# Will this change to a Trainium2 kernel pass its check?

The kernel runs 3 model parts in a row (electra, cnx2, lstm) on the 8 cores of one Trainium2 chip. It is written with Tile and Bass and kept as a source tree under src/, which a build step joins into one file. The check builds it, runs it in the instruction-level simulator with the race detector on, and compares the outputs with a reference. The source before the change passes.

## The change

~~~diff
--- a/src/cnx2/layer.py
+++ b/src/cnx2/layer.py
@@ -16,13 +16,13 @@
         prepare.fold_up(env, s, b)
         if b == 0:
             prepare.diagonals(env, s, 1, 0, 2)
-        load(2 if b == 0 else 1, h_mail[1])
+        load(2 if b == 0 else 5, h_mail[1])
         if b == 1:
             s.need(env.nc.gpsimd, "c_hall1")
             leave.share(env, s)
         ffn.up(env, s, b)
         response.share(env, s, b, z_mail)
-        load(2 if b == 0 else 6, z_mail)
+        load(2 if b == 0 else 4, z_mail)
         if b == 0:
             prepare.diagonals(env, s, 1, 2, 4)
         response.scale(env, s)
--- a/src/lstm/layer.py
+++ b/src/lstm/layer.py
@@ -15,11 +15,11 @@
 TAIL = ["2.project", "2.share_x", "1.up12", "1.down", "heat 4", "2.stats", "x 1.share_parts", "2.turn", "2.up", "2.down",
         "2.share_parts", "1.total", "1.share_out", "heat 5", "2.total", "2.share_out"]
 SENDS = ("share_x", "share_parts", "share_out")
-LOADS = (4, 3, 2, 2, 1, 1, 1)
+LOADS = (3, 2, 2, 1, 1)
 def run(env, s, loads):
     mails = {n: Mail(env, f"l_{n}") for n in ("x", "p0", "p1", "o0", "o1", "o2")}
     posts, rec = [Post(env, s, g, mails["x"], mails[f"p{g % 2}"], mails[f"o{g}"]) for g in range(3)], Recurrence(env, s)
-    env.stream.issue(s, [loads.pop(0) for _ in range(5)], gate=s.board["y1all1"][0])
+    env.stream.issue(s, [loads.pop(0) for _ in range(6)], gate=s.board["y1all1"][0])
     tables.warm(env, s, Act.Sigmoid)
     rows.gather(env, s)
     for i in range(STEPS):
--- a/src/schedule.py
+++ b/src/schedule.py
@@ -19,24 +19,21 @@
     exchange.hello(env, s)
     env.read_core_index("pool")
     env.stream.issue_pool(s, eloads.rows(env), columns.loads(env, "e_stage", eloads.vectors(env)), cloads.small(env, 0), cloads.small(env, 1), lloads.state(env))
-    down = eloads.third(env)
     env.stream.hold(env.nc.sync, "e_wv")
-    issue(s, eloads.second(env) + down[0:1])
+    issue(s, eloads.second(env) + eloads.third(env))
     env.read_core_index("sp")
-    wide, thin = lloads.w_in(env), lloads.w_back(env)
-    issue(s, eloads.residual(env) + thin[0:12])
+    issue(s, eloads.residual(env) + cloads.weights(env, 0) + cloads.weights(env, 1) + lloads.w_back(env)[0:36] + lloads.initial(env))
     qkv.run(env, s)
     attend.run(env, s)
     rows.between(env, s)
-    issue(s, down[1:] + cloads.weights(env, 0) + thin[24:] + lloads.initial(env), gate=s.board["e_mixR"][0])
     marks = rows.mix_out(env, s)
-    env.stream.issue_pool(s, lloads.w_back(env, "pool")[12:24])
+    env.stream.issue_pool(s, lloads.w_back(env, "pool")[36:])
     hid = ffn.up(env, s, marks)
     cprep.cols(env, s, 1, (2, 0))
     prepare.initial(env, s, (2, 1))
     cprep.diagonals(env, s, 0, 3, 7)
     leave.turn(env, s, ffn.down(env, s, hid))
-    return cloads.weights(env, 1) + wide + lloads.mlp_small(env) + lloads.mlp(env)
+    return lloads.w_in(env) + lloads.mlp_small(env) + lloads.mlp(env)
 def run(env):
     place(env.arena)
     constants.identity(env)
~~~

## Review

The change moves many loads from a gated issue after rows.between to the ungated start of src/schedule.py. This read asks what the unchanged schedule issues, in which order, and what is passed on to later layers.

~~~text
$ cat -n src/schedule.py | sed -n '1,75p'
1	from src.cnx2 import layer as cnx2
2	from src.cnx2 import loads as cloads
3	from src.cnx2 import prepare as cprep
4	from src.common import columns, constants, exchange
5	from src.common.lines import section
6	from src.common.map import place
7	from src.electra import attend, ffn, leave, qkv, rows
8	from src.electra import loads as eloads
9	from src.lstm import layer as lstm
10	from src.lstm import loads as lloads
11	from src.lstm import prepare
12	from src.lstm import rows as lrows
13	def electra(env, s):
14	    issue = env.stream.issue
15	    x, small = eloads.first(env)
16	    issue(s, x)
17	    issue(s, small, queue=env.nc.scalar)
18	    constants.build(env, s, 3072)
19	    exchange.hello(env, s)
20	    env.read_core_index("pool")
21	    env.stream.issue_pool(s, eloads.rows(env), columns.loads(env, "e_stage", eloads.vectors(env)), cloads.small(env, 0), cloads.small(env, 1), lloads.state(env))
22	    down = eloads.third(env)
23	    env.stream.hold(env.nc.sync, "e_wv")
24	    issue(s, eloads.second(env) + down[0:1])
25	    env.read_core_index("sp")
26	    wide, thin = lloads.w_in(env), lloads.w_back(env)
27	    issue(s, eloads.residual(env) + thin[0:12])
28	    qkv.run(env, s)
29	    attend.run(env, s)
30	    rows.between(env, s)
31	    issue(s, down[1:] + cloads.weights(env, 0) + thin[24:] + lloads.initial(env), gate=s.board["e_mixR"][0])
32	    marks = rows.mix_out(env, s)
33	    env.stream.issue_pool(s, lloads.w_back(env, "pool")[12:24])
34	    hid = ffn.up(env, s, marks)
35	    cprep.cols(env, s, 1, (2, 0))
36	    prepare.initial(env, s, (2, 1))
37	    cprep.diagonals(env, s, 0, 3, 7)
38	    leave.turn(env, s, ffn.down(env, s, hid))
39	    return cloads.weights(env, 1) + wide + lloads.mlp_small(env) + lloads.mlp(env)
40	def run(env):
41	    place(env.arena)
42	    constants.identity(env)
43	    with section(env, "main") as s:
44	        left = electra(env, s)
45	        cnx2.run(env, s, left)
46	        posts = lstm.run(env, s, left)
47	        banks = [b[:] for b in env.arena.banks]
48	        for line in (s.pe, s.act, s.dve):
49	            s.done(line, line.n, *banks)
50	    leave.store(env)
51	    lrows.store(env)
52	    for p in posts:
53	        p.store()
~~~

The schedule places tiles through place from src/common/map.py, imported at line 6. This read asks how it stacks the lists of the tiles that the early loads fill.

~~~text
$ cat -n src/common/map.py | sed -n '1,80p'
1	from src.cnx2 import plan as cnx2
2	from src.common import constants
3	from src.common.arena import TOTAL
4	from src.electra import plan as electra
5	from src.lstm import plan as lstm
6	def place(a):
7	    small = a.stack(0, constants.PLAN + cnx2.CONSTS + cnx2.SHARED + lstm.CONSTS)
8	    weights = a.stack(small, electra.WEIGHTS)
9	    assert a.stack(small, lstm.MLP + lstm.POST_ROWS) <= weights
10	    kept = a.stack(weights, electra.KEPT + cnx2.MAIL + cnx2.KEPT)
11	    state = a.stack(kept, lstm.STATE)
12	    bridge = a.stack(state, electra.CONSTS + electra.BRIDGE)
13	    work = max(a.stack(bridge, electra.FRONT), a.stack(bridge, electra.BACK), a.stack(state, cnx2.WORK))
14	    cweights = a.stack(work, cnx2.WEIGHTS)
15	    assert a.stack(work, lstm.POST) <= cweights
16	    end = a.stack(cweights, lstm.RECUR + lstm.STORED)
17	    assert end <= TOTAL
~~~

src/common/map.py lines 8 to 9 stack the lstm MLP and POST_ROWS over the electra WEIGHTS, and lines 13 to 16 put cnx2 WEIGHTS and lstm RECUR above work. The gated issue at src/schedule.py line 31 took lists from the lstm loads. This read asks how many loads w_back, w_in, initial, mlp_small and mlp return and which tiles they fill.

~~~text
$ cat -n src/lstm/loads.py | sed -n '1,50p'
1	from concourse import bass
2	from src.common import columns
3	from src.common.stream import Load
4	from src.lstm.config import BATCH, CT, SLOTS, UNITS, V
5	def state(env):
6	    a, ins, u0 = env.arena, env.ins, env.pid["pool"] * UNITS
7	    return [Load("l_h0", a["l_h0"][:], ins["lstm_h0"]),
8	            *[Load("l_c0", a["l_c0"][BATCH * j:BATCH * j + BATCH, :], ins["lstm_c0"][:, bass.ds(u0 + V * j, V)]) for j in range(CT)]]
9	def initial(env):
10	    a, b_in = env.arena, env.ins["lstm_b_in"].rearrange("(g u) -> g u", g=4)[:, bass.ds(env.pid["sp"] * UNITS, UNITS)]
11	    return [Load("l_bin", a["l_bin"][:], b_in.partition_broadcast(128))]
12	def w_in(env):
13	    src = env.ins["lstm_w_in"].rearrange("(k p) (g u) -> p k g u", p=128, g=4)[:, :, :, bass.ds(env.pid["sp"] * UNITS, UNITS)]
14	    return [Load("l_win", env.arena["l_win"][:, 6 * h:6 * h + 6, g, :], src[:, 6 * h:6 * h + 6, g, :]) for g in range(4) for h in range(2)]
15	def w_back(env, queue="sp"):
16	    src = env.ins["lstm_w_back"].rearrange("(r s q) (g u) -> s g r q u", r=8, s=SLOTS, q=16, g=4)[:, :, :, :, bass.ds(env.pid[queue] * UNITS, UNITS)]
17	    return [Load("l_wback", env.arena["l_wback"][:, s, g, :], src[s, g]) for s in range(SLOTS) for g in range(4)]
18	def mlp_small(env):
19	    a, ins = env.arena, env.ins
20	    out = columns.loads(env, "l_stage", [ins[f"lstm_{n}"] for n in ("g_m", "b_m", "b_mup")])
21	    out += [Load("l_bo", a["l_bo"][:], ins["lstm_b_o"].partition_broadcast(128)), Load("l_bmd", a["l_bmd"][:], ins["lstm_b_mdown"].partition_broadcast(128))]
22	    return out
23	def mlp(env):
24	    a, ins = env.arena, env.ins
25	    wo = ins["lstm_w_o"].rearrange("(r s q) c -> s r q c", r=8, s=SLOTS, q=16)
26	    out = [Load("l_wo", a["l_wo"][:, s, :], wo[s]) for s in range(SLOTS)]
27	    up = ins["lstm_w_mup"].rearrange("(k p) c -> p k c", p=128)
28	    out += [Load("l_wmup", a["l_wmup"][:, 3 * h:3 * h + 3, :], up[:, 3 * h:3 * h + 3, :]) for h in range(4)]
29	    down = ins["lstm_w_mdown"].rearrange("(m p) c -> p m c", p=128)
30	    return out + [Load("l_wmdown", a["l_wmdown"][:, m, :], down[:, m, :]) for m in range(3)]
~~~

src/lstm/loads.py shows l_bin as one load, l_win as eight, l_wback as 4 times SLOTS, and the MLP list partly sized by SLOTS. The stacks in src/common/map.py lines 7 to 16 take their lists from the lstm plan among others. This read asks which lists hold l_wback, l_bin and the MLP tiles.

~~~text
$ cat -n src/lstm/plan.py | sed -n '1,60p'
1	from src.common.arena import BF16, F32
2	from src.lstm.config import BATCH, CT, H, MID, ROWS, SLOTS, STEPS, UNITS, V
3	RECUR = [("l_win", (128, SLOTS, 4, UNITS), BF16), ("l_wback", (128, SLOTS, 4, UNITS), BF16)]
4	MLP = [("l_wmup", (128, SLOTS, MID), BF16), ("l_wmdown", (128, 3, H), BF16), ("l_wo", (128, SLOTS, UNITS), BF16)]
5	CONSTS = [
6	    ("l_bin", (128, 4, UNITS), BF16), ("l_bo", (128, UNITS), BF16), ("l_bmd", (128, UNITS), BF16), ("l_stage", (27, 128), BF16),
7	    ("l_col", (128, 27), F32), ("l_colb", (128, 27), BF16), ("l_bmup", (128, 3), F32),
8	]
9	STATE = [
10	    ("l_h0", (BATCH, H), BF16), ("l_h0p", (BATCH, H), BF16), ("l_c0", (128, V), BF16), ("l_hT", (128, STEPS + 1, SLOTS * BATCH), BF16),
11	    ("l_if", (128, 2, 2 * V), F32), ("l_o", (128, 2, V), F32), ("l_gc", (128, 2 * V), F32), ("l_m", (128, 2 * V), F32), ("l_tc", (128, V), F32),
12	    ("l_h", (128, V), BF16), ("l_hs", (V, 2, 128), BF16),
13	]
14	POST_ROWS = [
15	    ("l_y1r", (128, 3, 768), BF16), ("l_tr", (128, SLOTS, ROWS), BF16), ("l_xall", (128, 2, 8, UNITS), BF16), ("l_nT", (128, 2, SLOTS, ROWS), BF16),
16	]
17	POST = [
18	    ("l_xres", (128, 2, UNITS), F32), ("l_xo", (128, 3, UNITS), F32), ("l_xs", (128, UNITS), BF16),
19	    ("l_st", (128, 6), F32), ("l_stall", (128, 2, 8, 6), F32), ("l_mv", (128, 2, 8), F32), ("l_nx", (128, H), BF16),
20	    ("l_hid", (128, 3, ROWS), BF16), ("l_psend", (128, H), BF16), ("l_precv", (128, 3, 8, UNITS), BF16),
21	    ("l_own", (128, UNITS), BF16), ("l_out2", (128, 8, UNITS), BF16),
22	]
23	STORED = [(f"l_out{g}", (128, 8, UNITS), BF16) for g in range(2)]
~~~

The electra plan gives WEIGHTS, FRONT, BACK and BRIDGE to the stacks of src/common/map.py lines 8 to 13. This read asks in which list e_wdown lies and what shares its place.

~~~text
$ cat -n src/electra/plan.py | sed -n '1,60p'
1	from src.common.arena import BF16, F32
2	from src.electra.config import D, E, HEADS, KEEP
3	WEIGHTS = [
4	    ("e_wqk", (128, 4, 128), BF16), ("e_wv", (128, 4, 64), BF16), ("e_wo", (64, HEADS, D), BF16),
5	    ("e_wup", (128, 4, 2048), BF16), ("e_wdown", (128, 16, D), BF16),
6	    ("e_brow", (128, 2048), BF16),
7	]
8	CONSTS = [
9	    ("e_bqk", (128, 1), BF16), ("e_bqk32", (128, 1), F32), ("e_bv", (64, 1), BF16), ("e_bv32", (64, 1), F32),
10	    ("e_vec", (KEEP, 6, D), BF16),
11	    ("e_res", (KEEP, D), BF16), ("e_stage", (16, 128), BF16), ("col_a", (128, 16), F32),
12	]
13	BRIDGE = [
14	    ("e_mixT", (64, 648), BF16), ("e_mixR", (64, HEADS, KEEP), BF16), ("e_x1", (KEEP, D), F32), ("e_bias", (KEEP, D), F32), ("e_mv", (KEEP, 8), F32),
15	]
16	FRONT = [
17	    ("e_x", (128, 5, D), BF16), ("e_xT", (128, 4, 640), BF16), ("e_qT", (64, 640), BF16), ("e_kT", (64, 640), BF16),
18	    ("e_v", (128, 5, E), BF16), ("e_p", (128, 2, 640), BF16), ("e_pT", (128, 2, 5, 128), BF16), ("e_max", (128, 8), F32), ("e_sum", (128, 8), F32),
19	]
20	BACK = [
21	    ("e_t", (KEEP, D), F32), ("e_stats", (KEEP, 24), F32), ("e_nx", (KEEP, D), BF16),
22	    ("e_nT", (128, 4, KEEP), BF16), ("e_hid", (128, 16, KEEP), BF16),
23	]
24	KEPT = [("e_y0", (KEEP, D), BF16), ("e_y0all", (KEEP, HEADS, D), BF16)]
~~~

The plans show e_wdown in electra WEIGHTS, which map.py line 9 later gives to the lstm POST_ROWS. This read asks where in the lstm layer LOADS is consumed and what the gate y1all1 precedes.

~~~text
$ cat -n src/lstm/layer.py | sed -n '1,80p'
1	from concourse import mybir
2	from src.common import tables
3	from src.common.exchange import Mail
4	from src.common.heat import heat
5	from src.lstm import prepare, rows
6	from src.lstm.config import GROUP, SLOTS, STEPS
7	from src.lstm.post import Post
8	from src.lstm.recur import Recurrence
9	Act = mybir.ActivationFunctionType
10	PLAN = {
11	    4: ["0.project"], 5: ["0.share_x", "0.stats"], 6: ["0.turn"], 7: ["0.up01"], 8: ["0.up2", "1.project"], 9: ["1.share_x", "0.down", "1.stats"],
12	    10: ["0.share_parts", "1.turn", "0.total"], 11: ["0.share_out", "1.up0"],
13	}
14	HEATS = (4, 4, 4, 4, 3, 4, 3, 2, 2, 2, 3)
15	TAIL = ["2.project", "2.share_x", "1.up12", "1.down", "heat 4", "2.stats", "x 1.share_parts", "2.turn", "2.up", "2.down",
16	        "2.share_parts", "1.total", "1.share_out", "heat 5", "2.total", "2.share_out"]
17	SENDS = ("share_x", "share_parts", "share_out")
18	LOADS = (4, 3, 2, 2, 1, 1, 1)
19	def run(env, s, loads):
20	    mails = {n: Mail(env, f"l_{n}") for n in ("x", "p0", "p1", "o0", "o1", "o2")}
21	    posts, rec = [Post(env, s, g, mails["x"], mails[f"p{g % 2}"], mails[f"o{g}"]) for g in range(3)], Recurrence(env, s)
22	    env.stream.issue(s, [loads.pop(0) for _ in range(5)], gate=s.board["y1all1"][0])
23	    tables.warm(env, s, Act.Sigmoid)
24	    rows.gather(env, s)
25	    for i in range(STEPS):
26	        step(env, s, rec, posts, i)
27	        if i < len(LOADS):
28	            env.stream.issue(s, [loads.pop(0) for _ in range(min(LOADS[i], len(loads)))], gate=(rec.mails[i % 2].arrived, rec.arrived[i + 1]))
29	        if i == 8:
30	            rec.mails[0].arrived.hold(env.nc.sync, rec.arrived[9])
31	    assert not loads
32	    rec.close()
33	    rec.mails[(STEPS - 1) % 2].arrived.hold(env.nc.vector, rec.arrived[STEPS])
34	    posts[2].keep(STEPS - 1)
35	    tables.warm(env, s, Act.Sqrt)
36	    for name in TAIL:
37	        if name.startswith("heat"):
38	            heat(env, s.take((3, 1)), int(name[5:]))
39	        elif name.startswith("x "):
40	            s.need(env.nc.gpsimd, "xall2")
41	            stage(posts, name[2:])
42	        else:
43	            stage(posts, name)
44	    return posts
45	def stage(posts, name):
46	    g, what = name.split(".")
47	    getattr(posts[int(g)], what)()
48	def step(env, s, rec, posts, i):
49	    nc, names = env.nc, PLAN.get(i, [])
50	    if i == 0:
51	        env.stream.hold(nc.tensor, "l_bin", "l_win", "l_wback")
52	        s.need(nc.tensor, "part", "l_start")
53	        rec.bias(0)
54	        rec.gates_h(0, stop=False)
55	        s.need(nc.tensor, "y1t_first0")
56	        rec.gates_x(0, (0, 1, 2, 6, 7, 8))
57	        s.need(nc.tensor, "y1t_first1")
58	        rec.ready = s.pe(rec.gates_x(0, (3, 4, 5, 9, 10, 11), stop=True))
59	        s.need(nc.tensor, "y1t")
60	    else:
61	        rec.gates_h(i)
62	        for e in (nc.vector, nc.gpsimd):
63	            rec.mails[(i - 1) % 2].arrived.hold(e, rec.arrived[i])
64	        posts[(i - 1) // GROUP].keep(i - 1)
65	    for name in names:
66	        if name.split(".")[1] in SENDS:
67	            stage(posts, name)
68	    rec.cell(i)
69	    if i + 1 < STEPS:
70	        rec.bias(i + 1)
71	        rec.gates_x(i + 1, range(0, 8))
72	    rec.share(i)
73	    if i + 1 < STEPS:
74	        rec.gates_x(i + 1, range(8, SLOTS))
75	    if i + 1 < STEPS:
76	        heat(env, s.take((3, 0)), HEATS[i])
77	    for name in names:
78	        if name.split(".")[1] not in SENDS:
79	            stage(posts, name)
80	    if i in (0, 1, 2):
~~~

src/lstm/layer.py line 31 asserts that no load is left, line 28 gates each LOADS step on a mail arrival, and line 51 holds the tensor engine for l_bin, l_win and l_wback. The change also alters how many loads two points of the cnx2 layer take in block 1. This read asks in which order the load points, shares and waits stand there, and what load does with its gate.

~~~text
$ cat -n src/cnx2/layer.py | sed -n '1,60p'
1	from src.cnx2 import conv, ffn, finish, prepare, response
2	from src.common.exchange import Mail
3	from src.electra import leave
4	def run(env, s, loads):
5	    h_mail, y_mail = ([Mail(env, f"c_{n}{h}") for h in range(2)] for n in "hy")
6	    z_mail = Mail(env, "c_z")
7	    def load(n, mail):
8	        env.stream.issue(s, [loads.pop(0) for _ in range(min(n, len(loads)))], gate=(mail.arrived, mail.arrived.n))
9	    s.meet(env.nc.scalar, env.nc.vector)
10	    for b in range(2):
11	        conv.norm(env, s, conv.conv(env, s, b, lambda k: k % 4 if b == 0 else k))
12	        conv.share(env, s, h_mail)
13	        if b == 0:
14	            finish.enter(env, s)
15	        finish.residual(env, s, b)
16	        prepare.fold_up(env, s, b)
17	        if b == 0:
18	            prepare.diagonals(env, s, 1, 0, 2)
19	        load(2 if b == 0 else 1, h_mail[1])
20	        if b == 1:
21	            s.need(env.nc.gpsimd, "c_hall1")
22	            leave.share(env, s)
23	        ffn.up(env, s, b)
24	        response.share(env, s, b, z_mail)
25	        load(2 if b == 0 else 6, z_mail)
26	        if b == 0:
27	            prepare.diagonals(env, s, 1, 2, 4)
28	        response.scale(env, s)
29	        ffn.down(env, s, b, y_mail)
30	        if b == 0:
31	            prepare.diagonals(env, s, 1, 4, 7)
32	        finish.add(env, s, b == 1)
33	        load(4 if b == 0 else 0, y_mail[1])
34	    for h in range(2):
35	        s.need(env.nc.gpsimd, f"c_y1{h}")
36	        m = h_mail[h].send(env, env.arena["y1all"][:, h, :, :], env.arena["c_y1"][:, h, :], "repeat", "R p f -> S p R f")
37	        s.note(f"y1all{h}", (h_mail[h].arrived, m))
38	        h_mail[h].close(s, [f"c_hall{h}", "y1all"], [f"c_h{h}", "c_y1"])
39	        y_mail[h].close(s, ["c_recv"], ["c_send"])
40	    z_mail.close(s, ["c_sizes"], ["c_ssq"])
~~~

src/cnx2/layer.py shows load points of 2, 2 and 4 in block 0 and of 1, 6 and 0 in block 1; the diff turns the 1 into 5 and the 6 into 4. The list handed on by src/schedule.py line 39 must be empty at src/lstm/layer.py line 31, so its length counts. The count of the list left over rests also on columns.loads, used by mlp_small with three vectors. This read asks how many loads it returns.

~~~text
$ cat -n src/common/columns.py | sed -n '1,30p'
1	from src.common.arena import BF16
2	from src.common.stream import Load
3	def loads(env, stage, vectors):
4	    row, out = 0, []
5	    for v in vectors:
6	        n = v.shape[0] // 128
7	        out.append(Load(stage, env.arena[stage][row:row + n, :], v.rearrange("(n c) -> n c", c=128)))
8	        row += n
9	    return out
10	def turn(env, s, stage, rows, bank, f32, bf16=None):
11	    nc, a = env.nc, env.arena
12	    ps = s.take(bank).bitcast(BF16)[:, 0:rows]
13	    env.stream.hold(nc.tensor, stage)
14	    m = s.pe(nc.tensor.transpose(ps, a[stage][0:rows, :], a["ident"][0:rows, 0:rows]))
15	    s.pe.hold(nc.vector, m)
16	    for name in (f32, bf16) if bf16 else (f32,):
17	        m = s.dve(nc.vector.tensor_copy(out=a[name][:, 0:rows], in_=ps))
18	        s.note(name, (s.dve, m))
19	    s.give(bank, s.dve, m)
20	    s.done(s.pe, s.pe.n, stage, "ident", a.banks[bank[0]][:])
21	    s.done(s.dve, m, f32, *([bf16] if bf16 else []), a.banks[bank[0]][:])
22	    s.dve.hold(nc.vector, m)
~~~

The z_mail gate of block 1 now precedes four l_wo loads over bytes of electra WEIGHTS. This read asks which engine sends z_mail and what that send waits for.

~~~text
$ cat -n src/cnx2/response.py | sed -n '1,50p'
1	from concourse import mybir
2	from concourse.alu_op_type import AluOpType as Op
3	from src.cnx2.config import COL, GRN_EPS, MT
4	from src.common import tables
5	from src.common.heat import heat
6	Act = mybir.ActivationFunctionType
7	def share(env, s, b, mail):
8	    nc, a = env.nc, env.arena
9	    s.need(nc.gpsimd, "c_ssq")
10	    s.note("c_sizes", (mail.arrived, mail.send(env, a["c_sizes"][:], a["c_ssq"][:, 0:MT], "repeat", "R p f -> S p R f")))
11	    tables.warm(env, s, Act.Sqrt)
12	    s.need(nc.scalar, "c_ssq", "tiny")
13	    m = s.act(nc.scalar.activation(a["c_size"][:], a["c_ssq"][:, 0:MT], Act.Sqrt, bias=a["tiny"][:]))
14	    s.act.hold(nc.gpsimd, m)
15	    gs = s.pool(nc.gpsimd.tensor_tensor(out=a["c_gs"][:, 0:MT], in0=a["c_size"][:], in1=a[f"c_col{b}"][:, COL["grn"]:COL["grn"] + MT], op=Op.mult))
16	    s.note("c_gs", (s.pool, gs))
17	    s.done(s.act, m, "c_size", "c_ssq", "tiny")
18	    s.done(s.pool, gs, "c_gs", "c_size", f"c_col{b}")
19	def scale(env, s):
20	    nc, a, pe, act, dve = env.nc, env.arena, s.pe, s.act, s.dve
21	    bank, den, sc, hid = s.take((3, 1)), a["c_den"], a["c_scale"], a["c_hid"]
22	    dve.hold(nc.tensor, dve.n)
23	    heat(env, bank, 6)
24	    s.need(nc.scalar, "c_sizes")
25	    m = act(nc.scalar.activation(a["c_sizes"][:], a["c_sizes"][:], Act.Sqrt, bias=a["tiny"][:]))
26	    act.hold(nc.tensor, m)
27	    m = pe(nc.tensor.matmul(bank[:, 0:24], lhsT=a["mean32"][:], rhs=a["c_sizes"][:].rearrange("p r m -> p (r m)"), start=True, stop=True))
28	    heat(env, s.take((0, 0)), 3)
29	    pe.hold(nc.vector, m)
30	    m = dve(nc.vector.tensor_scalar(out=a["c_junk2"][:], in0=bank[:, 0:24], scalar1=1.0, scalar2=GRN_EPS, op0=Op.mult, op1=Op.add, accum_out=den[:, 0:1]))
31	    s.give((3, 1), dve, m)
32	    dve.hold(nc.vector, m)
33	    m = dve(nc.vector.reciprocal(den[:, 1:2], den[:, 0:1]))
34	    dve.hold(nc.vector, m)
35	    s.need(nc.vector, "c_gs", "c_hid")
36	    m = dve(nc.vector.tensor_scalar(out=sc[:, 0:MT], in0=a["c_gs"][:, 0:MT], scalar1=den[:, 1:2], scalar2=1.0, op0=Op.mult, op1=Op.add))
37	    dve.hold(nc.vector, m)
38	    dve.hold(nc.scalar, m)
39	    s.note("c_hid_0", (dve, dve(nc.vector.tensor_scalar_mul(hid[:, 0, :], hid[:, 0, :], sc[:, 0:1]))))
40	    s.note("c_hid_1", (act, act(nc.scalar.activation(hid[:, 1, :], hid[:, 1, :], Act.Copy, scale=sc[:, 1:2]))))
41	    s.note("c_hid_2", (dve, dve(nc.vector.tensor_scalar_mul(hid[:, 2, :], hid[:, 2, :], sc[:, 2:3]))))
42	    s.done(pe, pe.n, "c_sizes", "mean32")
43	    s.done(act, act.n, "c_hid", "c_scale", "c_sizes")
44	    s.done(dve, dve.n, "c_hid", "c_junk2", "c_den", "c_gs", "c_scale")
~~~

The last readers of the electra WEIGHTS bytes under l_wo decide whether l_wo may be loaded at z_mail of block 1. This read asks which engine reads e_wup and e_wdown and what follows it in src/electra/ffn.py.

~~~text
$ cat -n src/electra/ffn.py | sed -n '11,75p'
11	def up(env, s, marks):
12	    nc, a, ident, col, pe, act, dve = env.nc, env.arena, env.arena["ident"], env.arena["col_a"], s.pe, s.act, s.dve
13	    evac = []
14	    heat(env, s.take((1, 0)), 5)
15	    s.need(nc.scalar, "col_a")
16	    for k in range(4):
17	        bank = (1 + k // 2, k % 2)
18	        ps = s.take(bank)[:, 0:KEEP]
19	        dve.hold(nc.tensor, marks[k])
20	        m = pe(transpose(env, ps, a["e_nx"][:, 128 * k:128 * k + 128], ident[0:KEEP, 0:KEEP]))
21	        if k % 2:
22	            pe.hold(nc.scalar, m)
23	            evac.append((act, act(nc.scalar.activation(a["e_nT"][:, k, :], ps, Act.Identity, bias=col[:, 4 + k:5 + k], scale=col[:, k:k + 1]))))
24	        else:
25	            pe.hold(nc.vector, m)
26	            evac.append((dve, dve(nc.vector.tensor_scalar(out=a["e_nT"][:, k, :], in0=ps, scalar1=col[:, k:k + 1], scalar2=col[:, 4 + k:5 + k], op0=Op.mult, op1=Op.add))))
27	        s.give(bank, *evac[k])
28	    tables.warm(env, s, Act.Gelu_apprx_tanh)
29	    for line, m in evac:
30	        line.hold(nc.tensor, m)
31	    env.stream.hold(nc.tensor, "e_brow", "e_wup")
32	    done = []
33	    for g in range(4):
34	        bank = s.take(BANKS[g])
35	        for i in range(GROUP):
36	            m, ps = GROUP * g + i, bank[:, 128 * i:128 * i + KEEP]
37	            nc.tensor.matmul(ps, lhsT=a["e_brow"][:, 128 * m:128 * m + 128], rhs=a["ones"][:, 0:KEEP], start=True, stop=False)
38	            for k in range(4):
39	                mm = nc.tensor.matmul(ps, lhsT=a["e_wup"][:, k, 128 * m:128 * m + 128], rhs=a["e_nT"][:, k, :], start=False, stop=k == 3)
40	        mark = pe(mm)
41	        pe.hold(nc.scalar, mark)
42	        src = bank.rearrange("p (i c) -> p i c", i=GROUP)[:, :, 0:KEEP]
43	        done.append(act(nc.scalar.activation(a["e_hid"][:, GROUP * g:GROUP * g + GROUP, :], src, Act.Gelu_apprx_tanh)))
44	        s.give(BANKS[g], act, done[g])
45	    tables.warm(env, s, Act.Sqrt)
46	    s.done(pe, pe.n, "e_wup", "e_brow", "e_nT")
47	    s.done(act, act.n, "e_nT")
48	    s.done(dve, dve.n, "e_nT")
49	    return done
50	def down(env, s, hid):
51	    nc, a, vec, pe, pool = env.nc, env.arena, env.arena["e_vec"], s.pe, s.pool
52	    parts = []
53	    env.stream.hold(nc.tensor, "e_wdown")
54	    for half in range(2):
55	        ps = s.take((0, half))[0:KEEP, 0:HALF]
56	        for k in range(16):
57	            if half == 0 and k % GROUP == 0:
58	                s.act.hold(nc.tensor, hid[k // GROUP])
59	            mm = nc.tensor.matmul(ps, lhsT=a["e_hid"][:, k, :], rhs=a["e_wdown"][:, k, HALF * half:HALF * half + HALF], start=k == 0, stop=k == 15)
60	        parts.append((ps, pe(mm)))
61	    s.note("e_weights_free", (pe, pe.n))
62	    marks = normalize(env, s, parts, "e_x1")
63	    s.dve.hold(nc.gpsimd, marks[-1])
64	    m = pool(nc.gpsimd.tensor_tensor(out=a["e_y0"][:], in0=a["e_nx"][:], in1=vec[:, 4, :], op=Op.mult))
65	    pool.hold(nc.gpsimd, m)
66	    s.note("e_y0", (pool, pool(nc.gpsimd.tensor_tensor(out=a["e_y0"][:], in0=a["e_y0"][:], in1=vec[:, 5, :], op=Op.add))))
67	    s.done(pe, pe.n, "e_hid", "e_wdown")
68	    s.done(s.act, s.act.n, "e_hid", "e_mv")
69	    s.done(s.dve, s.dve.n, "e_t", "e_stats", "e_mv", "e_nx")
70	    s.done(pool, pool.n, "e_vec", "e_bias", "e_x1", "e_nx", "e_y0")
71	    return marks
~~~

src/electra/ffn.py lines 38 to 46 show PE as the reader of e_wup. The sizes SLOTS, UNITS, MID and H decide the bytes that l_wo, l_wmup and l_wmdown take. This read asks for their values in src/lstm/config.py.

~~~text
$ cat -n src/lstm/config.py | sed -n '1,20p'
1	STEPS, BATCH, H = 12, 32, 1536
2	UNITS, CT, V = 192, 4, 48
3	SLOTS = 12
4	MID = 384
5	GROUP = 4
6	ROWS = GROUP * BATCH
7	EPS = 1e-5
8	def weight_slot(c):
9	    return 3 * (c % CT) + c // CT
~~~

In response.py line 9 the z_mail send on gpsimd waits for c_ssq. This read asks in src/cnx2/ffn.py which engine makes c_ssq and whether it follows PE work of the block.

~~~text
$ cat -n src/cnx2/ffn.py | sed -n '8,65p'
8	def up(env, s, b):
9	    nc, a, pe, act, dve = env.nc, env.arena, s.pe, s.act, s.dve
10	    s.need(nc.tensor, f"c_wup{b}")
11	    for k in range(KT if b == 0 else 0):
12	        heat(env, s.take((k // 2, k % 2)), 1)
13	    ps = [s.take(bank)[:, PAD:PAD + POS] for bank in UP]
14	    heat(env, a.banks[3][:, 0, :], 3 if b == 0 else 8)
15	    hall = [a[f"c_hall{h}"][:].rearrange("p r (k t) -> p r k t", k=HK) for h in range(2)]
16	    def part(m, h):
17	        for i in range(HK):
18	            k = HK * h + i
19	            mm = nc.tensor.matmul(ps[m].rearrange("p (r t) -> p r t", t=OWN), lhsT=a[f"c_wup{b}"][:, k, 128 * m:128 * m + 128],
20	                                  rhs=hall[h][:, :, i, :], start=k == 0, stop=k == KT - 1)
21	        return mm
22	    s.need(nc.tensor, "c_hall0")
23	    part(0, 0)
24	    part(1, 0)
25	    s.need(nc.tensor, "c_hall1")
26	    marks = [pe(part(0, 1)), pe(part(1, 1))]
27	    part(2, 0)
28	    marks.append(pe(part(2, 1)))
29	    for m in range(MT):
30	        pe.hold(nc.scalar, marks[m])
31	        g = act(nc.scalar.activation(a["c_hid"][:, m, :], ps[m], Act.Gelu_apprx_tanh, bias=a[f"c_bup{b}"][:, m:m + 1]))
32	        s.give(UP[m], act, g)
33	        act.hold(nc.vector, g)
34	        q = dve(nc.vector.scalar_tensor_tensor(out=a["c_junk"][:, m, :], in0=a["c_hid"][:, m, :], scalar=1.0, in1=a["c_hid"][:, m, :], op0=Op.mult, op1=Op.mult, accum_out=a["c_ssq"][:, m:m + 1]))
35	    s.note("c_ssq", (dve, q))
36	    s.note("c_hid", (act, g))
37	    s.done(pe, pe.n, "c_hall0", "c_hall1", f"c_wup{b}")
38	    s.done(act, g, f"c_bup{b}")
39	    s.done(dve, dve.n, "c_junk", "c_ssq")
40	def down(env, s, b, mail):
41	    nc, a, pe, act, dve = env.nc, env.arena, s.pe, s.act, s.dve
42	    ps = [s.take((k // 2, k % 2)) for k in range(KT)]
43	    w, evac, ls = a[f"c_wdown{b}"], [], a[f"c_col{b}"][:, COL["ls"]:COL["ls"] + KT]
44	    env.stream.hold(nc.tensor, f"c_wdown{b}")
45	    s.need(nc.tensor, "c_hid_0")
46	    for k in range(KT):
47	        nc.tensor.matmul(ps[k][:, PAD:PAD + POS], lhsT=w[:, 0, 128 * k:128 * k + 128], rhs=a["c_hid"][:, 0, :], start=True, stop=False)
48	    s.need(nc.tensor, "c_hid_1", "c_hid_2")
49	    for e in (nc.scalar, nc.vector):
50	        mail[0].sent.hold(e, mail[0].sent.n)
51	        mail[1].sent.hold(e, mail[1].sent.n)
52	    for k in range(KT):
53	        for m in (1, 2):
54	            mm = nc.tensor.matmul(ps[k][:, PAD:PAD + POS], lhsT=w[:, m, 128 * k:128 * k + 128], rhs=a["c_hid"][:, m, :], start=False, stop=m == 2)
55	        mark = pe(mm)
56	        src = windows(ps[k], 0, OWN, 8, WIN)
57	        dst = a["c_send"][:, k // HK, :, :].rearrange("p s (k t) -> p s k t", k=HK)[:, :, k % HK, :]
58	        if k % 2 == 0:
59	            pe.hold(nc.scalar, mark)
60	            evac.append((act, act(nc.scalar.activation(dst, src, Act.Copy, scale=ls[:, k:k + 1]))))
61	        else:
62	            pe.hold(nc.vector, mark)
63	            evac.append((dve, dve(nc.vector.tensor_scalar_mul(dst, src, ls[:, k:k + 1]))))
64	        s.give((k // 2, k % 2), *evac[k])
65	        if k % HK == HK - 1:
~~~

response.py lines 9 to 10 send z_mail after c_ssq, which follows PE marks in src/cnx2/ffn.py lines 26 to 35. Does the changed kernel pass its check with the early loads?

## Verdict

1. The change issues e_wdown, cnx2 weights, 36 l_wback parts and l_bin before qkv; of these, e_mixR (schedule.py 31) gated down[1:], the cnx2 weights of block 0, l_wback [24:] and l_bin. Pool takes l_wback [36:].
2. Bytes: map.py 7-16 put cnx2 WEIGHTS above work, at least the end of FRONT and BACK, and RECUR above that; l_bin and e_wdown lie in their own stacked lists. No earlier owner was found there.
3. Readers hold by name: electra/ffn.py 53, cnx2/ffn.py 44, lstm/layer.py 51.
4. Count: left over are 8 l_win, 5 small, 12 l_wo, 4 l_wmup, 3 l_wmdown = 32. Taken are 2+2+4, 5+4, 6 and 3+2+2+1+1 = 32, so the assertion at lstm/layer.py 31 holds. l_wmup is issued by step 2, l_wo by step 0, l_wmdown by step 4.
5. Main risk: four l_wo loads now follow z_mail of block 1. l_wo starts at 9216+9216 = 18432, inside e_wup (9728 to 26112). PE reads e_wup in electra; z_mail follows c_ssq, which follows later PE marks (cnx2/ffn.py 26-35, response.py 9-10). Ordered.
6. In src/lstm/layer.py SP skips the arrival gates of steps 5 and 6; line 30 there still holds arrived[9]. The detector's rule for waits was not read, so that stays open, weighed as small.

Forecast: passes.

## The check

~~~text
tile_stack_electra_cnx2_lstm.py: 40 modules, 1553 lines
Relative error of output 0 in the simulator: 4.167e-03
Relative error of output 1 in the simulator: 5.171e-03
Relative error of output 2 in the simulator: 6.085e-03
1 passed
~~~

## What the pass rests on

The changed kernel passed, with errors of 4.2e-03 to 6.1e-03 as printed. The gates in src/cnx2/layer.py line 8 now precede l_wo loads. Where does the library raise RaceCondition or the read check?

~~~text
$ grep -rnE 'RaceCondition|potentially conflicting|SemaphoreRace' lib/concourse
(library or docs, not printed)
~~~

The grep pointed to race_detector.pyi lines 41 to 54 and bass_interp.py, where a worker failure is classed as a race; it did not show how two accesses are ordered. Does the kernel still pass once the loads in src/cnx2/layer.py line 8 have no arrival gate?

The mail gate in line 8 of src/cnx2/layer.py makes SP wait for mail arrivals of block 0, and in block 1 also of block 1, before it issues the leftover loads of each point. The change drops the e_mixR gate and moves four l_wo loads to this place, and their bytes lie inside e_wup. Without the gate SP runs from the early loads straight to l_wo while only its own ring slots hold it, so the DMA write is unordered with the PE matmuls in src/electra/ffn.py line 39. The kernel should fail with a data race.

~~~diff
--- a/src/cnx2/layer.py
+++ b/src/cnx2/layer.py
@@ -5,7 +5,7 @@
     h_mail, y_mail = ([Mail(env, f"c_{n}{h}") for h in range(2)] for n in "hy")
     z_mail = Mail(env, "c_z")
     def load(n, mail):
-        env.stream.issue(s, [loads.pop(0) for _ in range(min(n, len(loads)))], gate=(mail.arrived, mail.arrived.n))
+        env.stream.issue(s, [loads.pop(0) for _ in range(min(n, len(loads)))])
     s.meet(env.nc.scalar, env.nc.vector)
     for b in range(2):
         conv.norm(env, s, conv.conv(env, s, b, lambda k: k % 4 if b == 0 else k))
~~~

The build likely succeeds and the simulator stops with RaceCondition between an SP DMA write of l_wo and a PE read of e_wup in electra.

~~~text
tile_stack_electra_cnx2_lstm.py: 40 modules, 1553 lines
E   concourse.bass_interp.WorkerRaceCondition: Worker process crashed during simulation: 3 (exit code 1), 5 (exit code 1), 7 (exit code 1)
E   Worker 3 raised bass_rust.RaceCondition: Single-core race (core 2)
E   READ(timed_kernel/e_wup_130) without proper synchronization with prior op WRITE(timed_kernel/l_wo_135) that updates load10 to 96, but this READ only waited on load10 >= 16. The prior op is SDMA packets on HWDGE queue of SP (qSPDynamicHW) engines 0,1,2,3,4,5,6,7 (#64 on engine 0).
E   Prior Instruction I-1541 :  SP DMACopy wait:S[load10]>=80 out=[dt.bfloat16@timed_kernel/l_wo_135_set:[[2304, 128], [1, 1], [1, 192]]] in=[dt.bfloat16@lstm_w_o_set:[[36864, 8], [192, 16], [1, 192]]] queue=qSPDynamicHW mode=Copy oob_is_err=True cce_op=AluOpType.bypass single_packet=False ant_dge_precooked=False  update:S[load10]+=16 layer=timed_kernel
E   Current Instruction I-809 :  PE Matmult out=[dt.float32@pair3_set+256:[[1024, 128], [1, 86]]] in=[dt.bfloat16@timed_kernel/e_nT_183_set+172:[[344, 128], [1, 86]], dt.bfloat16@timed_kernel/e_wup_130_set+4352:[[8192, 128], [1, 128]]] start_tensor_calc=False stop_tensor_calc=False tile_size=(128, 128) tile_position=(0, 0)  layer=timed_kernel
E   Prior WRITE AP: PhysicalAccessPattern(ap=[[2304, 128], [1, 1], [1, 192]], offset=0, dtype=dt.bfloat16, dynamic_ap_info=None, memref='timed_kernel/l_wo_135', memsetref='timed_kernel/l_wo_135_set', shape_register=None, bass_ap=None)
E   Current READ AP: PhysicalAccessPattern(ap=[[8192, 128], [1, 128]], offset=4352, dtype=dt.bfloat16, dynamic_ap_info=None, memref='timed_kernel/e_wup_130', memsetref='timed_kernel/e_wup_130_set', shape_register=None, bass_ap=None)
E   Shadow view of prior WRITE:328
E   Shadow view of current READ:434
E   Prior Instruction Traceback:
E     File "test_sim_stack_electra_cnx2_lstm.py", line 1161, in test_tile_stack_electra_cnx2_lstm
E       _rtest()
E     File "test_sim_stack_electra_cnx2_lstm.py", line 867, in test_tile_stack_electra_cnx2_lstm
E       _ret = tile_stack_electra_cnx2_lstm_kernel(tc, ins, outs)
E     File "src/main.py:13, in tile_stack_electra_cnx2_lstm_kernel
E       schedule__run(common_env__Env(tc, ins, outs))
E     File "src/schedule.py:42, in schedule__run
E       cnx2_layer__run(env, s, left)
E     File "src/cnx2/layer.py:25, in cnx2_layer__run
E       load(2 if b == 0 else 4, z_mail)
E     File "src/cnx2/layer.py:8, in load
E       env.stream.issue(s, [loads.pop(0) for _ in range(min(n, len(loads)))])
E     File "src/common/stream.py:19, in issue
E       self.start(s, eng, load, self.ring[slot], common_stream__LOADED * (turn + 1))
E     File "src/common/stream.py:27, in start
E       eng.dma_start(out=load.dst, in_=load.src).then_inc(sem, common_stream__LOADED)
E   Current Instruction Traceback:
E     File "test_sim_stack_electra_cnx2_lstm.py", line 1161, in test_tile_stack_electra_cnx2_lstm
E       _rtest()
E     File "test_sim_stack_electra_cnx2_lstm.py", line 867, in test_tile_stack_electra_cnx2_lstm
E       _ret = tile_stack_electra_cnx2_lstm_kernel(tc, ins, outs)
E     File "src/main.py:13, in tile_stack_electra_cnx2_lstm_kernel
E       schedule__run(common_env__Env(tc, ins, outs))
E     File "src/schedule.py:41, in schedule__run
E       left = schedule__electra(env, s)
E     File "src/schedule.py:31, in schedule__electra
E       hid = electra_ffn__up(env, s, marks)
E     File "src/electra/ffn.py:39, in electra_ffn__up
E       mm = nc.tensor.matmul(ps, lhsT=a["e_wup"][:, k, 128 * m:128 * m + 128], rhs=a["e_nT"][:, k, :], start=False, stop=k == 3)
E   caused by RuntimeError: in instruction I-809: OpDebugInfo(OpDebugInfoData { op_name: None, tensorizer_id: None, filename: Some("tile_stack_electra_cnx2_lstm.py"), lineno: Some(923), bass_funcname: Some("electra_ffn__up"), kernel_name: Some("test_tile_stack_electra_cnx2_lstm:timed_kernel"), 
E   (The other workers' errors are in this exception's `raised`, and on stderr.)
1 failed
~~~

## Why

The four moved l_wo loads share bytes with e_wup, which PE reads at src/electra/ffn.py line 39. In the version that passed, SP waits at src/cnx2/layer.py line 8 for z_mail arrivals of block 1 before issuing them; the z_mail send follows c_ssq, which follows later PE marks. With the gates of that line removed, worker 3 raised RaceCondition: the SP write of l_wo, traced to line 25, updates load10 to 96, while the PE read of e_wup had waited only on load10 >= 16. All gates of that line went at once, so the run does not show which arrival suffices. In these runs, l_wo loads over e_wup held where SP had first waited for mail arrivals of the cnx2 layer, and raced where it had not.

Read before the verdict: src/schedule.py:1-75, src/common/map.py:1-80, src/lstm/loads.py:1-50, src/lstm/plan.py:1-60, src/electra/plan.py:1-60, src/lstm/layer.py:1-80, src/cnx2/layer.py:1-60, src/common/columns.py:1-30, src/cnx2/response.py:1-50, src/electra/ffn.py:11-75, src/lstm/config.py:1-20, src/cnx2/ffn.py:8-65.
